# Will this change to a Trainium2 kernel pass its check?

The kernel runs 3 model parts in a row (gemma, jetmoe, whisper) on the 8 cores of one Trainium2 chip. It is written with Tile and Bass and kept as a source tree under src/, which a build step joins into one file. The check builds it, runs it in the instruction-level simulator with the race detector on, and compares the outputs with a reference. The source before the change passes.

## The change

~~~diff
--- a/src/whisper/order.py
+++ b/src/whisper/order.py
@@ -93,9 +93,12 @@
     self_mix(k, (2,))
     gather_mixC(k)
     others["send0"]()
+    others["send1"]()
     others["turn2"]()
     others["turn_rest"]()
     k.background.settle()
+    others["send2"]()
+    others["send_rest"]()
     others["open_root"]()
     more_constants(k)
 def self_output(k):
@@ -107,9 +110,6 @@
     k.res1 = residual(k, k.xb, 4, 0, "res1")
     load_v(k, [k.MO, k.MC])
     o_projection(k, lambda: run("K40"), lambda: run("norms"))
-    k.others["send1"]()
-    k.others["send2"]()
-    k.others["send_rest"]()
     run("M2 T50 K41")
     swap_k(k, 0, 4)
     run("T51 v_bias K50 K51 M4")
@@ -162,8 +162,6 @@
     cross_mix(k, [(0, 5), (1, 5)], last=True)
     cross_out(k)
     gather_cmix(k)
-    k.nc.gpsimd.keepalive_nop([k.nc.gpsimd.lower_ap(tile[:]) for tile in (k.CO, k.CM)])
-    drip(k, 4)
 def cross_output(k, stores):
     warm, others = partial(keep_warm, k), k.others
     fold_up(k, (0, 1, 2))
@@ -174,7 +172,7 @@
     fold_up(k, (3, 4))
     final_residual(k)
     warm(4, 6)
-    mlp(k, lambda: drip(k, 6))
+    mlp(k, lambda: drip(k, 10))
     assert not k.drips
     exchange_partials(k)
     k.background.loads += stores()
~~~

## Review

The diff moves three exchange steps earlier in order.py, drops a keepalive_nop on CO and CM, and shifts four drips into mlp. Which calls does the first part of order.py sequence, and what does drip do?

~~~text
$ cat -n src/whisper/order.py | sed -n '1,80p'
1	from functools import partial
2	from src.common.arena import Space
3	from src.common.exchange import Exchange
4	from src.common.matmul import keep_warm
5	from src.common.plan import KV_BANKS_BESIDE_SCORES, WHISPER, WHISPER_BANKS, WHISPER_EARLY
6	from src.common.program import Layer
7	from src.common.steps import Background, run
8	from src.whisper.config import OFFSETS
9	from src.whisper.cross_attn import (
10	    cross_mix, cross_norm, cross_out, cross_scores, cross_softmax, cross_spread, cross_transpose, gather_cmix,
11	)
12	from src.whisper.cross_kv import conflicts, kv_units, swap_k, swap_v
13	from src.whisper.cross_query import (
14	    cross_q, cross_q_products, cross_q_tiles, cross_qc_tile, fold_cq, spread_cq, swap_cq,
15	)
16	from src.whisper.fold import ROWS
17	from src.whisper.loads import load_input, load_late, load_next, load_v, own_gain
18	from src.whisper.mlp import exchange_partials, final_residual, fold_up, gather_output, mlp, reduce_columns
19	from src.whisper.plan import input_tiles, remote_tiles
20	from src.whisper.again import take_again
21	from src.whisper.project import co_projection, input_columns, o_projection, residual
22	from src.whisper.self_attn import (
23	    evacuate_qk, evacuate_v, fold_qkv, gather_mixC, gather_mixO, project_qkv, self_mix, self_mix_transpose, self_scores,
24	    self_softmax, self_transposes, self_transposes_c, spread_qkv, swap_c,
25	)
26	from src.whisper.vectors import constants, feature_columns, late_constants, more_constants, row_tables
27	class Whisper(Layer):
28	    offsets = OFFSETS
29	    def __init__(self, program):
30	        super().__init__(program, "whisper", Space(program.arena, "whisper", WHISPER, WHISPER_BANKS))
31	        self.early_tile = partial(Space(program.arena, "whisper", WHISPER_EARLY, {}).tile, "early")
32	        self.work_tile = partial(self.tile, "work")
33	        self.mark = {}
34	        self.oT = None
35	        self.drips = []
36	def drip(k, n=1):
37	    for _ in range(min(n, len(k.drips))):
38	        k.drips.pop(0)()
39	def begin(k):
40	    own_gain(k)
41	def load(k):
42	    load_input(k)
43	    k.remote = remote_tiles(k)
44	    k.background = Background(k, kv_units(k), conflicts)
45	def open_exchange(k):
46	    k.ex = Exchange(k.net, [tile[:] for tile in k.remote], sends=19, lanes=1, stream="whisper", tally=True)
47	def take_input(k, exchange, summands, announce):
48	    x = input_columns(k, exchange, summands, announce)
49	    run(x, 1)
50	    k.lnA, out = feature_columns(k, k.rowsA, k.early_tile, "lnA", "columns", ROWS)
51	    out()
52	    run(x)
53	    constants(k)
54	    keep_warm(k, 10, 2)
55	def project_input(k):
56	    k.nc.scalar.preload_act_table_set("natural_log_exp_and_others")
57	    load_next(k)
58	    k.others["cut2"]()
59	    project_qkv(k, 0)
60	    project_qkv(k, 1)
61	    for i in range(3):
62	        fold_qkv(k, i)
63	    k.fold_qkv.split()
64	    project_qkv(k, 2)
65	    spread_qkv(k)
66	def self_attention(k):
67	    run, others = k.background.run, k.others
68	    evacuate_qk(k)
69	    swap_c(k)
70	    others["turn0"]()
71	    self_transposes(k)
72	    others["turn1"]()
73	    k.background.settle()
74	    self_scores(k, 0)
75	    self_scores(k, 1)
76	    evacuate_v(k)
77	    run("T00 T01")
78	    self_softmax(k, 0)
79	    self_softmax(k, 1)
80	    run("k_bias K00")
~~~

Lines 1 to 80 showed the imports and the first part of the layer: others["turn0"] and others["turn1"] come at 70 and 72, and drip pops entries of k.drips. What do the next phases call around the moved sends?

~~~text
$ cat -n src/whisper/order.py | sed -n '80,159p'
80	    run("k_bias K00")
81	    self_mix_transpose(k, (0, 1))
82	    run("K01")
83	    self_mix(k, (0, 1))
84	    gather_mixO(k)
85	    others["send_shared"]()
86	    self_transposes_c(k)
87	    run("T10 T11")
88	    self_scores(k, 2)
89	    self_softmax(k, 2)
90	    run("T20 K10 K11")
91	    self_mix_transpose(k, (2,))
92	    run("T21")
93	    self_mix(k, (2,))
94	    gather_mixC(k)
95	    others["send0"]()
96	    others["turn2"]()
97	    others["turn_rest"]()
98	    k.background.settle()
99	    others["open_root"]()
100	    more_constants(k)
101	def self_output(k):
102	    run = k.background.run
103	    row_tables(k)
104	    late_constants(k)
105	    run("own M0 K20 K21 T30 T31 T40 K30 K31 T41")
106	    k.background.settle()
107	    k.res1 = residual(k, k.xb, 4, 0, "res1")
108	    load_v(k, [k.MO, k.MC])
109	    o_projection(k, lambda: run("K40"), lambda: run("norms"))
110	    k.others["send1"]()
111	    k.others["send2"]()
112	    k.others["send_rest"]()
113	    run("M2 T50 K41")
114	    swap_k(k, 0, 4)
115	    run("T51 v_bias K50 K51 M4")
116	    fold_cq(k)
117	    k.others["done"]()
118	    load_late(k, [k.X1, k.ST1])
119	def value(k, f):
120	    k.background.run("V%d0 V%d1" % (f, f))
121	    k.background.settle()
122	    swap_v(k, f, f + 1)
123	def cross_attention(k):
124	    bg, run, others = k.background, k.background.run, k.others
125	    bg.settle()
126	    swap_k(k, 4, 6)
127	    cross_q_products(k)
128	    spread_cq(k)
129	    cross_q(k)
130	    swap_cq(k)
131	    others["add0"]()
132	    others["add1"]()
133	    cross_q_tiles(k)
134	    bg.settle()
135	    k.kv_banks[:] = KV_BANKS_BESIDE_SCORES
136	    k.res2 = residual(k, k.x1f, 5, 2, "res2", more=6)
137	    cross_scores(k, 0)
138	    run("V00")
139	    cross_qc_tile(k)
140	    cross_softmax(k, 0)
141	    run("V01 V10")
142	    cross_scores(k, 1)
143	    run("V11")
144	    bg.settle()
145	    swap_v(k, 0, 2)
146	    value(k, 2)
147	    cross_softmax(k, 1)
148	    k.nc.scalar.preload_act_table_set("gelu_apprx_tanh_and_others")
149	    value(k, 3)
150	    value(k, 4)
151	    cross_norm(k, 0)
152	    value(k, 5)
153	def cross_mixing(k):
154	    for g in range(2):
155	        for j in range(2):
156	            cross_transpose(k, j, g)
157	    keep_warm(k, 1, 6)
158	    cross_mix(k, [(g, f) for g in range(2) for f in range(4)] + [(0, 4), (1, 4)])
159	    cross_norm(k, 1)
~~~

Lines 1 to 80 left open what the send and turn entries of others are. Which lines of src/ define or call send0, send1, send2, send_rest, turn2, turn_rest and open_root?

~~~text
$ grep -rnE 'send_rest|send[012]|turn_rest|turn[012]|open_root|others|"send|"turn' src
src/jetmoe/order.py:9:    collect_ahead, fill_table, make_spread, send_ahead, send_shared, sum_ahead, turn_rest,
src/jetmoe/order.py:122:def open_root(k):
src/jetmoe/order.py:124:def others(k, background, bank):
src/jetmoe/order.py:126:    def send_rest():
src/jetmoe/order.py:143:        steps[f"turn{g}"] = lambda g=g: background.play(turn_rows(k, g, bank))
src/jetmoe/order.py:144:        steps[f"send{g}"], steps[f"add{g}"] = (lambda g=g: send(g)), (lambda g=g: add(g))
src/jetmoe/order.py:146:    steps["turn_rest"] = lambda: background.play([turn_rest(k, bank)])
src/jetmoe/order.py:147:    steps.update(send_rest=send_rest, send_shared=send_shared_rows, add_ahead=add_ahead, done=k.ex.settle)
src/jetmoe/order.py:148:    return dict(steps, open_root=lambda: open_root(k))
src/jetmoe/ahead.py:36:def turn_rest(k, bank):
src/whisper/order.py:56:    k.nc.scalar.preload_act_table_set("natural_log_exp_and_others")
src/whisper/order.py:58:    k.others["cut2"]()
src/whisper/order.py:67:    run, others = k.background.run, k.others
src/whisper/order.py:70:    others["turn0"]()
src/whisper/order.py:72:    others["turn1"]()
src/whisper/order.py:85:    others["send_shared"]()
src/whisper/order.py:95:    others["send0"]()
src/whisper/order.py:96:    others["turn2"]()
src/whisper/order.py:97:    others["turn_rest"]()
src/whisper/order.py:99:    others["open_root"]()
src/whisper/order.py:110:    k.others["send1"]()
src/whisper/order.py:111:    k.others["send2"]()
src/whisper/order.py:112:    k.others["send_rest"]()
src/whisper/order.py:117:    k.others["done"]()
src/whisper/order.py:124:    bg, run, others = k.background, k.background.run, k.others
src/whisper/order.py:131:    others["add0"]()
src/whisper/order.py:132:    others["add1"]()
src/whisper/order.py:148:    k.nc.scalar.preload_act_table_set("gelu_apprx_tanh_and_others")
src/whisper/order.py:168:    warm, others = partial(keep_warm, k), k.others
src/whisper/order.py:171:        others[name]()
src/schedule.py:51:    w.others = jetmoe.others(j, w.background, w.next_bank)
src/gemma/attention.py:35:    turn_out(k, "vector", pT, "turned", [p[:, ts(i, P)] for i in range(len(keys))])
src/common/plan.py:47:    "scores": 6, "turned": 1, "mix": 7,
~~~

Order.py printed the phases up to 159, and the grep placed the steps in src/jetmoe/order.py lines 122 to 148, with the sends at 144 to 147. What do send, send_rest, add and open_root issue there?

~~~text
$ cat -n src/jetmoe/order.py | sed -n '60,139p'
60	        overflow_flag(k)
61	        weigh_turn(k)
62	        load_slots_in_use(k)
63	def tile_ahead(k, b, between=lambda: None):
64	    transpose_half(k, b, 0, "vector")
65	    between()
66	    transpose_half(k, b, 1, "scalar")
67	    gather_tile(k, b)
68	def last_tiles(k):
69	    sum_squares(k, 0)
70	    gather_tile(k, 2)
71	    transpose_half(k, 2, 0, "vector")
72	    transpose_half(k, 2, 1, "scalar")
73	    sum_squares(k, 1)
74	    norm_scales(k, 0)
75	    gather_tile(k, 3)
76	    for b in (2, 3):
77	        sum_squares(k, b)
78	    for h in range(2):
79	        transpose_half(k, 3, h, "vector")
80	    norm_scales(k, 1)
81	def connect(k, more):
82	    remote = [k.hs_all, k.s_ahead, *k.ahead_recv, *k.y_recv]
83	    remote = [k.sx[0:OWN, :], *(tile[:] for tile in remote), *more]
84	    k.ex = Exchange(k.net, remote, sends=2 + 2 + len(k.ahead_recv) + N_GROUPS + len(more), lanes=4)
85	def before_routed(k):
86	    shared_products(k, 0)
87	    hs = [shared_activate(k, 0)]
88	    shared_products(k, 1)
89	    slot_scales_prepare(k)
90	    slot_scales(k)
91	    hs.append(shared_activate(k, 1))
92	    evacuate_gathered(k, (ND - 1,))
93	    shared_products(k, 2)
94	    shared_turn(k, 0, hs[0])
95	    evacuate_gathered(k, range(0, 4))
96	    shared_turn(k, 1, hs[1])
97	    hs.append(shared_activate(k, 2))
98	    evacuate_gathered(k, range(4, BLOCKS_BEFORE))
99	    shared_products(k, 3)
100	    shared_turn(k, 2, hs[2])
101	def routed(k):
102	    p = k.pipe
103	    keep_own_rows(k)
104	    gate_section(k, p)
105	    sent = shared_gather_send(k)
106	    load_window_starts(k)
107	    up_start_section(k, p)
108	    for arrival in sent:
109	        k.ex.announce(arrival)
110	    up_section(k, p)
111	    k.ex.announce(send_shared(k))
112	    down_section(k, p)
113	def send_first(k):
114	    k.ahead_sent = [send_ahead(k, 0, lane=False)]
115	def fallback(k, then):
116	    with k.tc.If(k.overflows > 0, preferred_fallthrough_block=True, label="overflow"):
117	        then(*recompute_dense(k))
118	def handed(k, m, tokens):
119	    return turned_pairs(k, m, tokens)
120	def announce_ahead(k):
121	    k.ex.announce(k.ahead_sent[0])
122	def open_root(k):
123	    k.ex_root = Exchange(k.net, [k.y[:]], sends=N_GROUPS * (TB - 1) + 1, lanes=1, stream="root")
124	def others(k, background, bank):
125	    steps, rows = {}, {}
126	    def send_rest():
127	        background.settle()
128	        k.ahead_sent.append(send_ahead(k, 1, lane=True))
129	    def send(g):
130	        background.settle()
131	        rows[g] = send_rows(k, g)
132	    def send_shared_rows():
133	        rows["shared"] = shared_rows_exchange(k)
134	    def add(g):
135	        if g == 0:
136	            k.ex.announce(rows["shared"])
137	        k.ex.announce(rows[g])
138	        background.play(sum_rows(k, g, bank))
139	    def add_ahead():
~~~

The earlier grep did not cover the drips or the keepalive. Which lines of src/ fill or empty drips, and which name keepalive_nop, the tiles CO and CM, or gather_cmix?

~~~text
$ grep -rnE 'drip|keepalive|\bCO\b|\bCM\b|gather_cmix' src
src/whisper/cross_attn.py:88:def gather_cmix(k):
src/whisper/cross_attn.py:89:    k.ex.gather(k.CO[:], k.cmixO[:])
src/whisper/cross_attn.py:90:    k.ex.gather(k.CM[:], k.cmixC[:])
src/whisper/order.py:10:    cross_mix, cross_norm, cross_out, cross_scores, cross_softmax, cross_spread, cross_transpose, gather_cmix,
src/whisper/order.py:35:        self.drips = []
src/whisper/order.py:36:def drip(k, n=1):
src/whisper/order.py:37:    for _ in range(min(n, len(k.drips))):
src/whisper/order.py:38:        k.drips.pop(0)()
src/whisper/order.py:164:    gather_cmix(k)
src/whisper/order.py:165:    k.nc.gpsimd.keepalive_nop([k.nc.gpsimd.lower_ap(tile[:]) for tile in (k.CO, k.CM)])
src/whisper/order.py:166:    drip(k, 4)
src/whisper/order.py:177:    mlp(k, lambda: drip(k, 6))
src/whisper/order.py:178:    assert not k.drips
src/whisper/project.py:43:    tiles = [(k.w_coO[:, r, :], k.CO[:, r, :]) for r in range(NC)]
src/whisper/project.py:45:        (k.w_coC[:, i, :], k.CM[:, 2 * i : 2 * i + 2, :].rearrange("p r t -> p (r t)")) for i in range(4)
src/whisper/plan.py:10:        vr=[P, NF, 192], vo=[P, NF, 128], CO=[P, NC, T], CM=[64, NC, TC], X2=[P, NK, T], Y3=[P, NK * T],
src/schedule.py:57:    w.drips += jetmoe.collections(j)
src/common/ordering.py:8:    nc.sync.keepalive_nop([nc.sync.lower_ap(tile[:]) for tile in tiles])
~~~

The steps send and send_rest call send_rows and send_ahead (src/jetmoe/order.py 126 to 131), and gather_cmix gathers CO and CM through k.ex. Which semaphores, lanes and announce rules does src/common/exchange.py apply to a scatter or a gather?

~~~text
$ cat -n src/common/exchange.py | sed -n '1,80p'
1	import concourse.bass as bass
2	from concourse.kernels.custom_comms import collective
3	from src.common.base import ALL, ALU, N_CORES
4	from src.common.peers import Peers
5	RING = 51
6	EVERY_ENGINE = 16
7	class Net:
8	    def __init__(self, tc):
9	        self.tc, self.nc, self.peers, self.opened = tc, tc.nc, Peers(tc), 0
10	    def block(self, buffers, slots, stream):
11	        n = slots if self.opened else RING
12	        self.opened += 1
13	        return self.tc.collective(replica_groups=ALL, shared_outs=list(buffers), sems=n, stream=stream)
14	class Exchange:
15	    def __init__(self, net, buffers, sends, lanes, stream=None, tally=False):
16	        self.tc, self.nc, self.peers = net.tc, net.nc, net.peers
17	        self.block = net.block(buffers, sends + lanes, stream)
18	        self.cc = self.block.__enter__()
19	        slots = list(self.cc.sems)[-(sends + lanes) :]
20	        self.arrivals, self.lanes, self.tally = slots[:sends], slots[sends:], tally
21	        self.unread = []
22	        self.to_root = []
23	        self.at_root = []
24	    def _lane(self, wanted=True):
25	        if not wanted:
26	            return None
27	        lane = self.lanes.pop(0)
28	        self.lanes.append(lane)
29	        while not self.tally and any(u[0] is lane for u in self.unread):
30	            self._settle_oldest()
31	        return lane
32	    def _close(self):
33	        if self.block is not None:
34	            self.block.__exit__(None, None, None)
35	            self.block = None
36	    def _sent(self, lane, count, sources):
37	        self._close()
38	        if lane is not None:
39	            self.unread.append((lane, count, sources))
40	    @property
41	    def last_send(self):
42	        return self.cc.last_trigger
43	    def everyone(self, dst, src, announce=True, lane=True, **pattern):
44	        arrived, lane = self.arrivals.pop(0), self._lane(lane)
45	        how = {} if lane is None else {"local_sem": lane}
46	        inc = self.cc.remote_dma_broadcast_einops(dst, src, remote_sem=arrived, **how, **pattern)
47	        self._sent(lane, self.nc.gpsimd.remote_dma_broadcast_local_sem_inc, [src])
48	        if announce:
49	            self.announce((arrived, inc, [dst]))
50	        return arrived, inc, [dst]
51	    def scatter(self, dst, src, pattern, **how):
52	        return self.everyone(dst, src, rearrange=pattern, **how)
53	    def gather(self, dst, src, lane=True):
54	        free = " ".join("abcd"[: len(src.shape) - 1])
55	        return self.everyone(dst, src, lane=lane, repeat=f"R p {free} -> S p R {free}")
56	    def announce(self, arrival):
57	        sem, inc, buffers = arrival
58	        self.cc.wait_inc(sem, inc, acquire=buffers)
59	    def _transfer(self, to, mask, pieces, arrived):
60	        pieces = [([src], [bass.Dst(dst, rid=to.rid, pnc=to.pnc, write_sem=arrived.sem)]) for dst, src in pieces]
61	        return bass.RemoteDMATransfer(dma_engine_mask=mask, pieces=pieces, alu_op=bass.HOSTGEN_ALU_COPY)
62	    def pair(self, moves):
63	        arrived, lane = self.arrivals.pop(0), self._lane()
64	        share = EVERY_ENGINE // len(moves(0))
65	        for arm, rank in self.peers.arms():
66	            transfers = []
67	            for n, (flip, pieces) in enumerate(moves(rank % 2)):
68	                to, mask = self.peers.reach(arm, rank ^ flip)
69	                mine = sum(1 << e for e in range(n * share, (n + 1) * share))
70	                assert mask & mine == mine, (arm.logical, mask)
71	                transfers.append(self._transfer(to, mine, pieces, arrived))
72	            self.cc.remote_dma_fused(transfers, local_sem=lane)
73	        every = [piece for parity in range(2) for _, pieces in moves(parity) for piece in pieces]
74	        self._sent(lane, EVERY_ENGINE, [src for _, src in every])
75	        self.announce((arrived, EVERY_ENGINE, [dst for dst, _ in every]))
76	    def route(self, moves, engines, buffers, lane=True):
77	        arrived, lane = self.arrivals.pop(0), self._lane(lane)
78	        how = {} if lane is None else {"local_sem": lane}
79	        for arm, rank in self.peers.arms():
80	            free, transfers = (1 << EVERY_ENGINE) - 1, []
~~~

Lanes come round robin, without tally, re-using a lane that is still unread first settles the oldest sends until it is free (line 29; whisper's own exchange sets tally), and each arrival has its own slot. The sends call background.settle first, and order.py imports Background from src/common/steps.py. What do settle, play and run do to pending work?

~~~text
$ cat -n src/common/steps.py | sed -n '1,80p'
1	def run(steps, count=None):
2	    while count is None or count > 0:
3	        try:
4	            next(steps)
5	        except StopIteration:
6	            return
7	        if count is not None:
8	            count -= 1
9	def play(*steps):
10	    for step in steps:
11	        if callable(step):
12	            step()
13	        elif isinstance(step, tuple):
14	            run(*step)
15	        else:
16	            run(step)
17	class Background:
18	    def __init__(self, k, units, conflicts):
19	        self.k, self.units, self.conflicts = k, units, conflicts
20	        self.copy_out, self.pending, self.loads = None, "", []
21	    def run(self, names, load=1):
22	        for name in names.split():
23	            assert not (self.pending and self.conflicts(self.pending, name)), (self.pending, name)
24	            self.play([self.units.pop(name)], name)
25	            for _ in range(min(load, len(self.loads))):
26	                self.loads.pop(0)(self.k.last)
27	    def play(self, units, name=""):
28	        for unit in units:
29	            copy_out = unit()
30	            self.settle()
31	            self.copy_out, self.pending = copy_out, name
32	    def settle(self):
33	        if self.copy_out:
34	            self.copy_out()
35	        self.copy_out, self.pending = None, ""
36	    def load_rest(self, instruction):
37	        while self.loads:
38	            self.loads.pop(0)(instruction)
~~~

The exchange code gave no memory addresses. Which offsets, sizes and banks does src/common/plan.py hold, and which whisper areas lie beside jetmoe's?

~~~text
$ cat -n src/common/plan.py | sed -n '1,80p'
1	from src.common.arena import check_apart
2	CONST = (210688, 1568)
3	GEMMA = {
4	    "h2": (0, 18432),
5	    "hid0": (18432, 18432),
6	    "hid1": (36864, 18432),
7	    "hid2": (55296, 18432),
8	    "hid3": (73728, 18432),
9	    "wo": (92160, 9216),
10	    "wr": (101376, 9216),
11	    "w0": (110592, 24576),
12	    "w1": (135168, 24576),
13	    "w2": (159744, 24576),
14	    "keep": (184320, 26368),
15	}
16	GEMMA_Y = (162176, 18432)
17	JETMOE = {
18	    "ring": (0, 90112),
19	    "hs_all": (90112, 11264),
20	    "mine1": (105472, 1024),
21	    "mine0": (159744, 1536),
22	    "xT": (110592, 16384),
23	    "recv": (126976, 8192),
24	    "rows": (135168, 8064),
25	    "ws": (143232, 11264),
26	    "early": (154496, 5248),
27	    "x": (162176, 18432),
28	    "late": (180608, 3712),
29	    "keep": (184320, 23808),
30	}
31	DENSE = {"w": (0, 24576), "hid": (121856, 5120), "x": (65728, 16384)}
32	WHISPER_LOADED = [(32768, 32960), (86208, 3904)]
33	WHISPER = {
34	    "remote": (0, 32768),
35	    "first": (32768, 57344),
36	    "memT": (90112, 15360),
37	    "late": (106496, 20480),
38	    "late2": (135168, 8064),
39	    "wide": (143232, 15744),
40	    "work": (180608, 22080),
41	    "x": (208128, 2560),
42	    "gain": (212256, 32),
43	}
44	WHISPER_EARLY = {"early": (110592, 16384)}
45	GEMMA_BANKS = {
46	    "xT": (0, 1, 6), "rot": 7, "k": 2, "v": 3, "q": (4, 5),
47	    "scores": 6, "turned": 1, "mix": 7,
48	    "gain": (2, 3), "y": (2, 3), "row_y": 1, "row_x": 1, "sum_y": 0, "sum_x": 6, "x1T": 0, "r2": 6,
49	    "w_gate": (4, 2), "w_up": (5, 3),
50	    "w_gate_piped": (0, 2, 4), "w_up_piped": (1, 3, 5),
51	    "y2": (6, 5), "row_z": (0, 0, 0, 1), "sum_z": (7, 2, 7, 0),
52	}
53	DOWN_BANKS = ((0, 3), (3, 3), (6, 3), (9, 1), (10, 3), (13, 3))
54	CUT_BANKS = ({"vector": 0, "scalar": 1}, {"vector": 2, "scalar": 3}, {"vector": 4, "scalar": 5})
55	AHEAD_BANKS = ((6, "vector"), (7, "scalar"))
56	WHISPER_BANKS = {
57	    "columns": 0, "qkv_rows": 1, "qkv_gb": (0, 1), "x_own": 6,
58	    "qk": 6, "v": 7, "qk_turned": 5, "qkc_turned": 7,
59	    "self_scores": (6, 5, 7), "self_P": 6, "self_mix": 5,
60	    "project": (5, 6), "gram": 7,
61	    "memT": (0, 1),
62	    "cq_rows": 0, "cq_gb": 5, "cq": 7, "cq_turned": 7, "cqc": 5,
63	    "scores": (0, 3), "P": (0, 1, 3, 4), "norm": 0, "mix": 2, "mix_c": 5,
64	    "up_gb": 4, "x2_turned": 7, "up": (0, 1, 2, 3, 4), "ln3": 6, "down": (7, 5, 0), "reduce": 4,
65	}
66	KV_BANKS = [2, 3, 4]
67	KV_BANKS_BESIDE_SCORES = [6, 7]
68	check_apart([JETMOE[r] for r in ("ws", "early", "late")], [GEMMA[r] for r in ("hid0", "h2", "wo")])
69	check_apart([WHISPER["x"], *WHISPER_LOADED], DENSE.values())
70	check_apart([JETMOE[r] for r in ("mine0", "mine1")], [*DENSE.values(), *(WHISPER[r] for r in WHISPER)])
71	check_apart([JETMOE[r] for r in ("x", "ws", "rows", "keep", "recv", "early", "hs_all")], DENSE.values())
72	check_apart([JETMOE["x"]], [WHISPER[r] for r in WHISPER])
73	check_apart([JETMOE[r] for r in ("x", "ws", "rows", "keep", "recv", "early")], WHISPER_EARLY.values())
74	assert GEMMA_Y == JETMOE["x"]
~~~

The plan put whisper's wide over jetmoe's ws and late2 over rows. But the moved sends also took away their background.settle before run("M2 T50 K41"), which left open what whisper does with the background step pending after o_projection. Which units does src/whisper/cross_kv.py build, on which banks, and which pairs does conflicts forbid?

~~~text
$ cat -n src/whisper/cross_kv.py | sed -n '1,80p'
1	from src.common.base import ALU, BF16, F32, P, ts
2	from src.common.evacuate import copy, shifted
3	from src.common.matmul import accumulate, turn
4	from src.common.plan import KV_BANKS
5	from src.whisper.config import HF, NF, NK
6	from src.whisper.vectors import vector_units
7	ON_ACT = (1, 2)
8	def conflicts(pending, name):
9	    return pending[0] == "T" and name[0] != "T" and pending[1] == name[1]
10	def kv_units(k):
11	    nc = k.nc
12	    k.space.lay(k, "memT", memT=[P, NK, HF])
13	    k.space.lay(k, "remote", kn=[P, 2 * HF], kco=[P, HF], vn=[P, NF, 320])
14	    k.space.lay(k, "remote", F32, b_ckf=[P, 3])
15	    k.kv_banks = list(KV_BANKS)
16	    def bank():
17	        k.kv_banks.append(k.kv_banks.pop(0))
18	        return k.kv_banks[-1]
19	    k.next_bank = bank
20	    def frames(f):
21	        return slice(128 * f, 128 * f + 128)
22	    def transpose(f, half):
23	        def unit():
24	            pt = k.bank("memT", [P, 5, 128], BF16, turn=half)
25	            blocks = [k.mem[f][:, 5 * half + a :: NK] for a in range(5)]
26	            k.last = turn(nc, [pt[:, a, :] for a in range(5)], blocks, k.const.ident)
27	            dst = k.memT[:, 5 * half : 5 * half + 5, frames(f)]
28	            return lambda: copy(nc, "scalar" if half or f in ON_ACT else "vector", dst, pt[:])
29	        return unit
30	    def k_heads(f, n):
31	        cell = {}
32	        dst, bias = k.kn[:, HF * n + 128 * f : HF * n + 128 * f + 128], k.b_ckf[:, n : n + 1]
33	        cols = slice(192 * n, 192 * n + 128)
34	        def multiply(half):
35	            pairs = [(k.w_ck[half][:, a, cols], k.memT[:, 5 * half + a, frames(f)]) for a in range(5)]
36	            k.last = accumulate(nc, cell["ps"][:], pairs, start=half == 0, stop=half == 1)
37	        def first():
38	            cell["ps"] = k.bank(bank(), [P, 128])
39	            multiply(0)
40	        def second():
41	            multiply(1)
42	            return lambda: shifted(nc, "scalar" if n or f in ON_ACT else "vector", dst, cell["ps"][:], bias)
43	        def whole():
44	            first()
45	            return second()
46	        return first, second, whole
47	    def k_middle(f):
48	        def unit():
49	            ps = k.bank(bank(), [P, 128])
50	            for a in range(NK):
51	                for b in range(2):
52	                    nc.tensor.matmul(
53	                        ps[ts(b, 64), :], lhsT=k.w_ck[a // 5][:, a % 5, 128:192], rhs=k.memT[:, a, frames(f + b)],
54	                        start=a == 0, stop=a == NK - 1,
55	                    )
56	            def out():
57	                for b in range(2):
58	                    shifted(nc, "scalar", k.kco[0:64, frames(f + b)], ps[ts(b, 64), :], k.b_ckf[ts(b, 64), 2:3])
59	            return out
60	        return unit
61	    def v_frames(f):
62	        cell = {}
63	        def multiply(half):
64	            pairs = [(k.memT[:, 5 * half + a, frames(f)], k.w_cv[half][:, a, :]) for a in range(5)]
65	            k.last = accumulate(nc, cell["ps"][:], pairs, start=half == 0, stop=half == 1)
66	        def first():
67	            cell["ps"] = k.bank(bank(), [P, 320])
68	            multiply(0)
69	        def second():
70	            ps = cell["ps"]
71	            multiply(1)
72	            return lambda: nc.vector.tensor_tensor(out=k.vn[:, f, :], in0=ps[:], in1=k.b_cvb[:], op=ALU.add)
73	        return [first, second]
74	    k_bias, norms, own, v_bias = vector_units(k, bank)
75	    units = dict(k_bias=k_bias, norms=norms, own=own, v_bias=v_bias)
76	    for f in range(NF):
77	        v = v_frames(f)
78	        for n in range(2):
79	            units[f"T{f}{n}"] = transpose(f, n)
80	            for part, unit in zip(("a", "b", ""), k_heads(f, n)):
~~~

Order.py line 109 hands o_projection two callables that run K40 and norms. In which order does src/whisper/project.py call them, and does it settle the last one?

~~~text
$ cat -n src/whisper/project.py | sed -n '1,70p'
1	from src.common.base import ALU, F32
2	from src.common.evacuate import copy, scaled, scaled_blocks, shifted
3	from src.common.matmul import accumulate
4	from src.common.norms import share_moments
5	from src.whisper.config import CW, D, NC, T
6	def input_columns(k, exchange, summands, announce):
7	    nc = k.nc
8	    here, there = zip(*(summands(m, T) for m in range(2)))
9	    ps = k.bank("x_own", [CW // 2, 2, T])
10	    def add(pairs, m, first=False, last=False):
11	        accumulate(nc, ps[:, m, :], pairs, start=first, stop=last, skip_group_check=True)
12	    add(here[0], 0, first=True)
13	    add(here[1], 1)
14	    announce()
15	    add(there[0], 0, last=True)
16	    add(there[1], 1, last=True)
17	    half, raw = (k.early_tile(f"x0{n}", [CW // 2, 2, T]) for n in "hr")
18	    scaled_blocks(nc, "vector", half[:], ps[:], k.own_g[:])
19	    gather_x(exchange, half, k.X0, lane=False)
20	    copy(nc, "vector", raw[:], ps[:])
21	    k.xb = k.early_tile("xb", [CW // 2, 2, T], F32)
22	    yield
23	    st, k.junk = k.early_tile("x0_st", [T, 2], F32), k.tile("work", "junk", [T, T], F32)
24	    share_moments(k, exchange, [raw[:, m, :] for m in range(2)], D, st[:], k.junk[:], k.ST0[:], "gram", lane=False)
25	    copy(nc, "scalar", k.xb[:], raw[:])
26	def residual(k, res, bias, gain, name, more=None):
27	    nc = k.nc
28	    scaled_res = k.tile("work", name + "_g", [80, 2, T], F32)
29	    for m in range(2):
30	        shifted(nc, "vector", res[:, m, :], res[:, m, :], k.own[:, m, bias : bias + 1])
31	        scaled(nc, "vector", scaled_res[:, m, :], res[:, m, :], k.own[:, m, gain : gain + 1])
32	    final = res
33	    if more is not None:
34	        final = k.tile("work", name + "_f", [80, 2, T], F32)
35	        for m in range(2):
36	            shifted(nc, "vector", final[:, m, :], res[:, m, :], k.own[:, m, more : more + 1])
37	    return res, scaled_res, k.own[:, :, gain], final
38	def o_projection(k, waiting, meanwhile):
39	    tiles = [(k.w_oO[:, r, :], k.MO[:, r, :]) for r in range(NC)]
40	    tiles += [(k.w_oC[:, q, :], k.MC[:, q, :]) for q in range(2)]
41	    k.x1f = project_columns(k, tiles, NC, k.res1, "x1", k.X1, k.ST1, waiting, meanwhile)
42	def co_projection(k, meanwhile):
43	    tiles = [(k.w_coO[:, r, :], k.CO[:, r, :]) for r in range(NC)]
44	    tiles += [
45	        (k.w_coC[:, i, :], k.CM[:, 2 * i : 2 * i + 2, :].rearrange("p r t -> p (r t)")) for i in range(4)
46	    ]
47	    k.x2f = project_columns(k, tiles, NC, k.res2, "x2", k.X2, k.ST2, lambda: None, meanwhile)
48	def project_columns(k, tiles, split, res, name, X, ST, waiting, meanwhile):
49	    nc = k.nc
50	    full_res, scaled_res, gain, final_res = res
51	    yps = [k.bank("project", [80, T], turn=m) for m in range(2)]
52	    half = k.tile("work", name + "h", [80, 2, T])
53	    for m in range(2):
54	        first = accumulate(nc, yps[m][:], [(w[:, m::2], act) for w, act in tiles[:split]], stop=False)
55	    k.mark.setdefault("o", first)
56	    waiting()
57	    for m in range(2):
58	        accumulate(nc, yps[m][:], [(w[:, m::2], act) for w, act in tiles[split:]], start=False)
59	    for m in range(2):
60	        nc.vector.scalar_tensor_tensor(
61	            out=half[:, m, :], in0=yps[m][:], scalar=gain[:, m : m + 1], in1=scaled_res[:, m, :],
62	            op0=ALU.mult, op1=ALU.add,
63	        )
64	    gather_x(k.ex, half, X)
65	    raw = k.tile("work", name + "r", [80, 2, T])
66	    for m in range(2):
67	        nc.vector.tensor_tensor(out=raw[:, m, :], in0=yps[m][:], in1=full_res[:, m, :], op=ALU.add)
68	    meanwhile()
69	    st = k.tile("work", name + "_st", [T, 2], F32)
70	    share_moments(k, k.ex, [raw[:, m, :] for m in range(2)], D, st[:], k.junk[:], ST[:], "gram")
~~~

Conflicts (cross_kv.py 8 to 9) forbids only a pending T step before a step other than T with the same index, so norms pending before M2 trips no assert, and project_columns starts norms at 68 without settling it. Vector_units comes through the import at cross_kv.py line 6, from src/whisper/vectors.py. What does its norms unit multiply, on which bank, and what does the deferred copy-out write?

~~~text
$ cat -n src/whisper/vectors.py | sed -n '50,129p'
50	        diagonal(pool, cols, n)
51	    diagonal(pool, k.tokC[:], 2 * NB)
52	def feature_columns(k, rows, tile, name, bank, width=None):
53	    nc, n = k.nc, rows.shape[0]
54	    ps = k.bank(bank, [P, NK, n])
55	    for a in range(NK):
56	        last = nc.tensor.matmul(ps[:, a, :], lhsT=rows[:, a::NK], rhs=k.const.ident[:n, :n], start=True, stop=True)
57	    k.mark.setdefault("columns", last)
58	    cols = tile(name, [P, NK, width or n])
59	    if width:
60	        nc.vector.memset(cols[:], 0.0)
61	    return cols, lambda: copy(nc, "vector", cols[:, :, 0:n], ps[:])
62	def own_columns(k, m):
63	    return bass.ds(k.col0 + m, CW // 2, 2)
64	def vector_units(k, bank):
65	    nc = k.nc
66	    def k_bias():
67	        ps = k.bank(bank(), [P, 3])
68	        one = k.const.ones[0:1, 0:1]
69	        for n in range(2):
70	            nc.tensor.matmul(ps[:, n : n + 1], lhsT=k.b_ck[:, 192 * n : 192 * n + 128], rhs=one, start=True, stop=True)
71	        for lo in (0, 64):
72	            nc.tensor.matmul(ps[lo : lo + 64, 2:3], lhsT=k.b_ck[:, 128:192], rhs=one, start=True, stop=True)
73	        return lambda: copy(nc, "vector", k.b_ckf[:], ps[:])
74	    def norms():
75	        k.lnB, out = feature_columns(k, k.rowsB, partial(k.tile, "late2", at=LNB_AT), "lnB", bank(), ROWS)
76	        return out
77	    def own():
78	        ps = k.bank(bank(), [80, 2, 7])
79	        for m in range(2):
80	            nc.tensor.matmul(
81	                ps[:, m, 0:4], lhsT=k.rowsB[:, own_columns(k, m)], rhs=k.const.ident[:4, :4], start=True, stop=True
82	            )
83	            nc.tensor.matmul(ps[:, m, 4:7], lhsT=k.rowsO[:, m::2], rhs=k.const.ident[:3, :3], start=True, stop=True)
84	        k.own = k.tile("work", "own", [80, 2, 7], F32)
85	        return lambda: copy(nc, "vector", k.own[:], ps[:])
86	    def v_bias():
87	        ps = k.bank(bank(), [P, 320])
88	        spread_row(nc, ps[:], k.b_cv[:], k.const)
89	        k.b_cvb = k.tile("work", "b_cv_bc", [P, 320])
90	        return lambda: copy(nc, "scalar", k.b_cvb[:], ps[:])
91	    return k_bias, norms, own, v_bias
~~~

The mlp callback of line 177 in order.py issues the drips. At which point in src/whisper/mlp.py is it called, and how often?

~~~text
$ cat -n src/whisper/mlp.py | sed -n '8,80p'
8	    nc = k.nc
9	    if ms[0] == 0:
10	        k.upgb_ps = k.bank("up_gb", [P, NM, 2])
11	    for m in ms:
12	        pairs = [(k.w_up[:, a, m::NM], k.lnB[:, a, 2:4]) for a in range(NK)]
13	        accumulate(nc, k.upgb_ps[:, m, :], [*pairs, (k.b_up[:, m::NM], k.second[:, 0:2])])
14	    if ms[-1] == NM - 1:
15	        k.upGB = k.tile("work", "upGB", [P, NM, 2], F32)
16	        copy(nc, "scalar", k.upGB[:], k.upgb_ps[:])
17	def final_residual(k):
18	    nc = k.nc
19	    pt = k.bank("x2_turned", [T, 2, 80])
20	    turn(nc, [pt[:, m, :] for m in range(2)], [k.x2f[:, m, :] for m in range(2)], k.const.ident32)
21	    k.res3 = k.tile("work", "res3", [T, CW], F32)
22	    nc.vector.tensor_copy(k.res3[:].rearrange("t (q m) -> t m q", m=2), pt[:])
23	def mlp(k, beside):
24	    nc = k.nc
25	    ups = [k.bank("up", [P, T], turn=m) for m in range(NM)]
26	    dn = [k.bank("down", [P, n, T], turn=b) for b, n in enumerate((5, 3, 2))]
27	    bc = k.tile("work", "ln3_bc", [P, 2, T], F32)
28	    dg = k.tile("work", "ln3_dg", [T, 2, 2, T])
29	    k.hid = k.tile("work", "hid", [P, NM, T])
30	    pre = k.tile("work", "pre", [P, NM, T], F32)
31	    bc_ps, ident = [], k.const.ident[:T, :T]
32	    def diagonals(c, col, engine):
33	        scaled(nc, engine, dg[:, c, 0, :], ident, col)
34	        return lambda: diagonal_rest(nc, dg[:, c, 1, :], ident, col, dg[:, c, 0, :])
35	    def spread(c):
36	        bc_ps.append(spread_diagonals(k, "ln3", [dg[:, c, n, :] for n in range(2)], k.const.ones[:T, :]))
37	    def spread_copy(c):
38	        copy(nc, "scalar", bc[:, c, :], bc_ps[c][:])
39	    def up(m):
40	        last = accumulate(nc, ups[m][:], [(k.w_up[:, a, m::NM], k.X2[:, a, :]) for a in range(NK)])
41	        k.mark.setdefault("up", last)
42	    def center(m):
43	        nc.vector.scalar_tensor_tensor(
44	            out=pre[:, m, :], in0=bc[:, 0, :], scalar=k.upGB[:, m, 0:1], in1=ups[m][:], op0=ALU.mult,
45	            op1=ALU.add,
46	        )
47	    def gelu(m):
48	        eng = nc.gpsimd if m % 2 else nc.vector
49	        eng.tensor_tensor(out=pre[:, m, :], in0=pre[:, m, :], in1=bc[:, 1, :], op=ALU.mult)
50	        nc.scalar.activation(
51	            out=k.hid[:, m, :], in_=pre[:, m, :], func=ACTF.Gelu_apprx_tanh, bias=k.upGB[:, m, 1:2], scale=1.0
52	        )
53	    up(0)
54	    up(1)
55	    st = k.tile("work", "ln3_tot", [T, 4], F32)
56	    nmean = shared_moments(nc, st, k.ST2[:])
57	    rest_of_mean = diagonals(0, nmean, "scalar")
58	    var = variance(nc, st, EPS)
59	    rstd = k.tile("work", "ln3_rstd", [T, 1], F32)[:]
60	    rsqrt_by_power(nc, rstd, var, k.const)
61	    beside()
62	    rest_of_mean()
63	    spread(0)
64	    up(2)
65	    diagonals(1, rstd, "vector")()
66	    spread_copy(0)
67	    center(0)
68	    spread(1)
69	    spread_copy(1)
70	    up(3)
71	    center(1)
72	    gelu(0)
73	    up(4)
74	    gelu(1)
75	    for m in (2, 3, 4):
76	        center(m)
77	        gelu(m)
78	    down(k, dn)
79	def down(k, dn):
80	    nc = k.nc
~~~

Mlp calls beside once, at line 61, so ten drips issued there fit the assert at order.py 178; norms copies lnB, settled after M2's products. Done still settles the lanes. Open: LNB_AT, the descriptor queue depth and the values of TB and N_GROUPS were not read. Does the changed kernel pass?

## Verdict

1. send1, send2 and send_rest move before open_root; the keepalive goes; four drips join six in mlp.
2. Send sources: turn1 is settled at order.py 73, turn2's last copy by turn_rest's play at 97, turn_rest at 98, and both later sends stay behind that settle. Jetmoe's ws and rows underlie whisper's wide and late2; done at 117 still waits the lanes out. The old order wrote lnB (late2) before send_rest, so an earlier send likely only helps.
3. Lanes: the order among these sends is unchanged, so exchange.py 27 to 31 rotates alike; arrivals keep one slot each. Root has its own stream (src/jetmoe/order.py 123).
4. Weightiest: send1 used to settle norms before M2. Now norms is pending. conflicts (cross_kv.py 8 to 9) concerns T only; norms and M2 take successive banks of three (plan.py 66), and play copies norms out after M2's products, before T50 and fold_cq.
5. Drips: beside runs once (mlp.py 61); four plus six equals ten, so the assert holds.
6. Keepalive: co_projection reads CO and CM behind announce's acquire, so Pool's wait likely guarded only timing.
7. Open: queue depth, weighed as small.

Forecast: passes.

## The check

~~~text
tile_stack_gemma_jetmoe_whisper.py: 53 modules, 3397 lines
Relative error of output 0 in the simulator: 7.891e-03
Relative error of output 1 in the simulator: 8.938e-03
Relative error of output 2 in the simulator: 9.927e-03
1 passed
~~~

## What the pass rests on

The run passed: outputs 0 to 2 differ from the reference by 7.891e-03, 8.938e-03 and 9.927e-03. The open points on LNB_AT and queue depth did no harm in this run. Does the check catch send_rest once it no longer follows turn_rest, which fills its source ahead_send[1]?

The moved send_rest scatters ahead_send[1] (src/jetmoe/ahead.py 44 to 48), and turn_rest's copy-out on scalar fills that tile (line 42) when settle plays it. In the changed order the source is written first because send_rest stands behind turn_rest and calls settle before it scatters. With send_rest ahead of turn_rest, while send2 keeps its own settle and the lane order stays the same, the scatter should read bytes of ahead_send[1] that its own tensor never wrote, in a region that other tiles likely used before.

~~~diff
--- a/src/whisper/order.py
+++ b/src/whisper/order.py
@@ -95,10 +95,10 @@
     others["send0"]()
     others["send1"]()
     others["turn2"]()
+    others["send2"]()
+    others["send_rest"]()
     others["turn_rest"]()
     k.background.settle()
-    others["send2"]()
-    others["send_rest"]()
     others["open_root"]()
     more_constants(k)
 def self_output(k):
~~~

A bad read is likely: the simulator should stop at the scatter of ahead_send[1], with a message that its bytes are uninitialized or potentially conflicting with another tensor. A race report against turn_rest's later copy is the less likely outcome.

~~~text
tile_stack_gemma_jetmoe_whisper.py: 53 modules, 3397 lines
E   concourse.bass_interp.WorkerFailure: Worker process crashed during simulation: 1 (exit code 1), 2 (exit code 1), 7 (exit code 1), 8 (exit code 1)
E   Worker 1 raised RuntimeError: Attempt to read data for sbuf tensor jetmoe_ahead1_3557 (id: 213) accessed memory that's potentially conflicting with
E     - gemma_w_down34_3506 (debug: Some(OpDebugInfo(OpDebugInfoData { op_name: None, tensorizer_id: None, filename: Some("tile_stack_gemma_jetmoe_whisper.py"), lineno: Some(44), bass_funcname: Some("common_arena__Arena.place"), kernel_name: Some("test_tile_stack_gemma_jetmoe_whisper:timed_kernel"), 
E     - jetmoe_hsT_3533 (debug: Some(OpDebugInfo(OpDebugInfoData { op_name: None, tensorizer_id: None, filename: Some("tile_stack_gemma_jetmoe_whisper.py"), lineno: Some(44), bass_funcname: Some("common_arena__Arena.place"), kernel_name: Some("test_tile_stack_gemma_jetmoe_whisper:timed_kernel"), 
E    [len(self.mem_ids) = 443]
E   caused by RuntimeError: in instruction I-8118: OpDebugInfo(OpDebugInfoData { op_name: None, tensorizer_id: None, filename: Some("tile_stack_gemma_jetmoe_whisper.py"), lineno: Some(286), bass_funcname: Some("common_exchange__Exchange.everyone"), kernel_name: Some("test_tile_stack_gemma_jetmoe_whisper:timed_kernel"), 
E   (The other workers' errors are in this exception's `raised`, and on stderr.)
1 failed
~~~

## Why

In the changed src/whisper/order.py, send_rest moves earlier but still follows turn_rest and a settle. turn_rest leaves the copy into ahead_send[1] pending, settle issues it (src/common/steps.py), and send_rest itself calls settle before it scatters that tile (src/jetmoe/order.py, lines 126 to 128). The changed kernel passed. With send2 and send_rest placed ahead of turn_rest, worker 1 stopped in Exchange.everyone: the read of jetmoe_ahead1 potentially conflicted with gemma_w_down34 and jetmoe_hsT. That try bears out the order for send_rest alone; the runs do not isolate send1, send2, the removed keepalive_nop, the postponed drips, or norms, whose copy-out now follows M2's products.

In these runs, send_rest held when it followed turn_rest and the settle that issues its copy, and failed when it came before turn_rest.

Read before the verdict: src/whisper/order.py:1-80, src/whisper/order.py:80-159, src/jetmoe/order.py:60-139, src/common/exchange.py:1-80, src/common/steps.py:1-80, src/common/plan.py:1-80, src/whisper/cross_kv.py:1-80, src/whisper/project.py:1-70, src/whisper/vectors.py:50-129, src/whisper/mlp.py:8-80.
